# Will this change to a Trainium2 kernel pass its check?

The kernel runs 3 model parts in a row (fastc, vitl, phimoe) on the 8 cores of one Trainium2 chip. It is written with Tile and Bass and kept as a source tree under src/, which a build step joins into one file. The check builds it, runs it in the instruction-level simulator with the race detector on, and compares the outputs with a reference. The source before the change passes.

## The change

~~~diff
--- a/src/common/norm.py
+++ b/src/common/norm.py
@@ -8,7 +8,7 @@
         Buf(f"{tag}_cen", [P, chunks, n], BF16, first, last),
         Buf(f"{tag}_rstd", [P, n], F32, first, last),
     ]
-def feature_norm(k, tag, x, bank, mean, idle=(0, 4, 6), idle_bank=3, scaled=None):
+def feature_norm(k, tag, x, bank, mean, idle=(0, 4, 6), idle_bank=3, scaled=None, between=lambda: None):
     nc = k.nc
     xb, cen, rstd = (k.tile(f"{tag}_{s}") for s in ("xb", "cen", "rstd"))
     chunks, n = xb.shape[1], xb.shape[2]
@@ -24,12 +24,14 @@
         nc.scalar.copy(rstd[:], means)
         means = rstd[:]
     switch(k, LOGS)
-    for c in range(chunks + 1):
+    for c in range(chunks + 2):
         if c < chunks:
             nc.vector.tensor_tensor(cen[:, c, :], x[c], means, OP.subtract)
             nc.scalar.activation(xb[:, c, :], cen[:, c, :], ACT.Square)
-        if scaled and c:
-            nc.vector.tensor_scalar(scaled[0][:, c - 1, :], cen[:, c - 1, :], k.col(scaled[1], c - 1), None, OP.mult)
+        if c == 1:
+            between()
+        if scaled and c > 1:
+            nc.vector.tensor_scalar(scaled[0][:, c - 2, :], cen[:, c - 2, :], k.col(scaled[1], c - 2), None, OP.mult)
     warm(k, idle[1], idle_bank)
     ps = bank.next()
     for c in range(chunks):
--- a/src/fastc/config.py
+++ b/src/fastc/config.py
@@ -22,7 +22,7 @@
 W_F2DOWN = Weight("w_f2down", "fastc_w_f2down", HID, D, "rows", 4)
 FFN1 = dict(tag="f1", gain="g_f1", bias="b_f1", up=W_F1UP, b_up="b_f1up", down=W_F1DOWN, b_down="b_f1down", n=WIN)
 FFN2 = dict(tag="f2", gain="g_f2", bias="b_f2", up=W_F2UP, b_up="b_f2up", down=W_F2DOWN, n=OUT)
-EARLY = [("g_f1", 4), ("b_f1", 4), ("b_f1up", 16), ("b_f1down", 4), ("g_a", 4), ("b_a", 4), ("b_qk", 8), ("b_v", 1)]
+EARLY = [("g_f1", 4), ("b_f1", 4), ("b_f1up", 16), ("b_f1down", 4), ("g_a", 4), ("b_a", 4), ("b_v", 1)]
 LATE = [("b_o", 4), ("g_c", 4), ("b_c", 4), ("b_pw1", 8), ("taps", 36), ("g_dw", 4), ("b_dw", 4), ("b_pw2", 4), ("g_f2", 4), ("b_f2", 4), ("b_f2up", 16)]
 ALL8 = ("core_a", "core_b", "hbm")
 SHARDS = {"fastc_b_v": (ALL8,)}
--- a/src/fastc/ffn.py
+++ b/src/fastc/ffn.py
@@ -5,20 +5,23 @@
 from src.fastc import config as c
 def hidden(k, x, f, bank, ring, per_bank, between=lambda: None, idle=(0, 4, 6)):
     nc, n, tag = k.nc, f["n"], f["tag"]
-    h, hid = k.tile(f"h_{tag}"), k.tile(f"hid_{tag}")
-    cen, rstd = norm.feature_norm(k, tag, norm.chunks_of(x), bank, k.tile("mean512"), idle)
-    between()
-    norm.apply_features(k, cen, rstd[:], h, f["gain"], f["bias"])
+    h, hid, z, b = (k.tile(f"{s}_{tag}") for s in ("h", "hid", "z", "b"))
+    def ready():
+        between()
+        nc.vector.tensor_copy(h[:, :, n : n + 1].rearrange("p c o -> p (c o)"), k.cols(f["bias"], c.CH))
+    _, rstd = norm.feature_norm(k, tag, norm.chunks_of(x), bank, k.tile("mean512"), idle, scaled=(h[:, :, 0:n], f["gain"]), between=ready)
     switch(k, SILU)
-    for m in range(0, c.HID // 128, per_bank):
-        ps = ring.next()
-        group = range(m, min(m + per_bank, c.HID // 128))
-        for i in group:
-            at = (i - m) * n
-            held_weights(k, ps[:, at : at + n], f["up"], lambda j: h[:, j, :], i * 128, i * 128 + 128)
-        for i in group:
-            at = (i - m) * n
-            nc.scalar.activation(hid[:, i, :], ps[:, at : at + n], ACT.Silu, bias=k.col(f["b_up"], i))
+    ups = k.cols(f["b_up"], c.HID // 128)
+    for turn, m in enumerate(range(0, c.HID // 128, per_bank)):
+        count = min(per_bank, c.HID // 128 - m)
+        ps = ring.next()[:, 0 : count * (n + 1)].rearrange("p (m t) -> p m t", t=n + 1)
+        for i in range(count):
+            held_weights(k, ps[:, i, :], f["up"], lambda j: h[:, j, :], (m + i) * 128, (m + i) * 128 + 128)
+        bias, out = b[:, m : m + count], z[:, turn % 2, 0:count, :]
+        nc.vector.tensor_tensor(bias, ps[:, :, n : n + 1].rearrange("p m o -> p (m o)"), ups[:, m : m + count], OP.add)
+        nc.vector.tensor_tensor(out, ps[:, :, 0:n], rstd[:].unsqueeze(1).to_broadcast([128, count, n]), OP.mult)
+        for i in range(count):
+            nc.scalar.activation(hid[:, m + i, :], out[:, i, :], ACT.Silu, bias=bias[:, i : i + 1])
     switch(k, LOGS)
     return hid
 def residual(k, x, f):
--- a/src/fastc/load.py
+++ b/src/fastc/load.py
@@ -12,15 +12,16 @@
 def vectors(k, group, names, engine):
     get = lambda n: [(0, 0, params.whole(k.src(f"fastc_{n}")))]
     row = lambda n, col: (0, col, k.src(f"fastc_{n}").rearrange("(h d) -> h d", d=c.HEAD))
-    special = {"b_qk": [row("b_q", 0), row("b_k", c.HEAD)], "b_v": [row("b_v", 0), row("b_v", c.HEAD)], "taps": [(0, 0, k.src("fastc_taps").rearrange("j (c p) -> (j c) p", p=128))]}
+    special = {"b_v": [row("b_v", 0), row("b_v", c.HEAD)], "taps": [(0, 0, k.src("fastc_taps").rearrange("j (c p) -> (j c) p", p=128))]}
     params.load(k, group, names, {n: special[n] if n in special else get(n) for n, _ in names}, engine)
 def rows(k):
     for tile, name in (("b_row", "b_f2down"), ("g_out", "g_out"), ("b_out", "b_out")):
         k.stream.load([k.tile(tile)], [(k.tile(tile)[:], k.src(f"fastc_{name}").partition_broadcast(128))])
 def first_weights(k):
     c.W_F1UP.load(k, range(2))
+def second_weights(k):
+    c.W_F1UP.load(k, range(2, 4))
 def early_weights(k):
-    c.W_F1UP.load(k, range(2, 4))
     c.W_F1DOWN.load(k)
     for weight in (c.W_Q, c.W_K, c.W_V):
         weight.load(k)
--- a/src/fastc/plan.py
+++ b/src/fastc/plan.py
@@ -11,7 +11,11 @@
         Buf("x1", wide(c.WIN), F32, "f1", "mix"),
         Buf("x2", wide(c.WIN), F32, "mix", "conv"),
         Buf("x3", wide(c.OUT), F32, "conv", "leave"),
-        Buf("h_f1", wide(c.WIN), BF16, "f1", "f1"),
+        Buf("h_f1", wide(c.WIN + 1), BF16, "f1", "f1"),
+        Buf("z_f1", [P, 2, 2, c.WIN], F32, "f1", "f1"),
+        Buf("b_f1", [P, 16], F32, "f1", "f1"),
+        Buf("z_f2", [P, 2, 3, c.OUT], F32, "f2", "f2"),
+        Buf("b_f2", [P, 16], F32, "f2", "f2"),
         Buf("hid_f1", [P, c.HID // P, c.WIN], BF16, "f1", "f1"),
         Buf("h_own", wide(c.OWN), BF16, "qkv", "qkv"),
         Buf("cos_n", [P, 2, 2, 32], BF16, "start", "qkv"),
@@ -19,6 +23,8 @@
         Buf("cos_t", [P, 2, c.OWN], BF16, "f1", "qkv"),
         Buf("swap", [P, P], BF16, "f1", "qkv"),
         Buf("w_qk", [P, c.CH, 8, P], BF16, "f1", "qkv"),
+        Buf("bqk_row", [1, 8, P], BF16, "start", "qkv"),
+        Buf("ones_row", [1, c.OWN], BF16, "f1", "qkv"),
         Buf("qk", [P, 8, c.OWN], BF16, "qkv", "qkv"),
         Buf("qk_c", [P, 3, c.OWN], BF16, "qkv", "qkv"),
         Buf("qk_s", [P, 3, c.OWN], BF16, "qkv", "qkv"),
@@ -41,7 +47,7 @@
         Buf("tap_diag", [P, c.TAPS * c.CH, P], BF16, "f1", "conv"),
         Buf("conv", wide(c.OUT), F32, "conv", "conv"),
         Buf("act", wide(c.OUT), BF16, "conv", "conv"),
-        Buf("h_f2", wide(c.OUT), BF16, "f2", "f2"),
+        Buf("h_f2", wide(c.OUT + 1), BF16, "f2", "f2"),
         Buf("hid_f2", [P, c.HID // P, c.OUT], BF16, "f2", "v_in"),
         Buf("half_b", [P, c.CH], F32, "f1", "conv"),
         Buf("b_glu", [P, 2 * c.CH], F32, "mix", "conv"),
--- a/src/fastc/qkv.py
+++ b/src/fastc/qkv.py
@@ -1,6 +1,6 @@
 from src.common import norm
 from src.common.project import held_rows
-from src.common.types import ACT, OP, P
+from src.common.types import OP, P
 from src.fastc import config as c
 GROUPS = ((0, 3), (3, 6), (6, 8))
 PARTS = (("b", c.A, c.B), ("a", 0, c.A))
@@ -11,10 +11,11 @@
     nc.gpsimd.memset(k_aug[c.HEAD : c.HEAD + 1, :], 1.0)
     nc.gpsimd.memset(k.tile("v_ext")[:, :, c.HEAD : c.HEAD + 1], 1.0)
     nc.gpsimd.memset(k.tile("mix_nat")[:], 0.0)
+    nc.gpsimd.memset(k.tile("ones_row")[:], 1.0)
 def weights(k):
-    for at, w, copy in ((0, c.W_Q, k.nc.scalar.copy), (c.HEAD, c.W_K, k.nc.vector.tensor_copy)):
+    for at, w in ((0, c.W_Q), (c.HEAD, c.W_K)):
         src = k.tile(f"{w.name}0")[:].rearrange("p c (h d) -> p c h d", d=c.HEAD)
-        copy(k.tile("w_qk")[:, :, :, at : at + c.HEAD], src)
+        k.nc.gpsimd.tensor_copy(k.tile("w_qk")[:, :, :, at : at + c.HEAD], src)
 def landing(k):
     return [k.tile(n) for n in ("qk_got", "v_ext", "v_got_a")]
 def normed(k, x, bank):
@@ -32,34 +33,36 @@
     def products(lo, hi):
         ps = cut(ring.next(), hi - lo)
         for h in range(lo, hi):
-            held_rows(k, ps[:, h - lo, :], lambda j: w[:, j, h, :], lambda j: own[:, j, :], c.CH)
-        for h in range(lo, hi):
-            nc.scalar.activation(qk[:, h, :], ps[:, h - lo, :], ACT.Identity, bias=k.col("b_qk", h))
-    def turned(lo, hi):
+            for j in range(c.CH):
+                nc.tensor.matmul(ps[:, h - lo, :], lhsT=w[:, j, h, :], rhs=own[:, j, :], start=j == 0, stop=False)
+            nc.tensor.matmul(ps[:, h - lo, :], lhsT=k.tile("bqk_row")[:, h, :], rhs=k.tile("ones_row")[:], start=False, stop=True)
+        nc.scalar.copy(qk[:, lo:hi, :], ps)
+    def turned(lo, hi, copy):
         n = hi - lo
-        ps = cut(ring.next(), n)
-        nc.tensor.matmul(ps, lhsT=k.tile("swap")[:], rhs=qk[:, lo:hi, :], start=True, stop=True)
         wide = lambda i: table[:, i, :].unsqueeze(1).to_broadcast([P, n, c.OWN])
         nc.vector.tensor_tensor(qc[:, 0:n, :], qk[:, lo:hi, :], wide(0), OP.mult)
-        nc.vector.tensor_tensor(qs[:, 0:n, :], ps, wide(1), OP.mult)
-        nc.vector.tensor_tensor(out[:, lo:hi, :], qc[:, 0:n, :], qs[:, 0:n, :], OP.add)
-    def values(part, at, n):
+        nc.vector.tensor_tensor(qs[:, 0:n, :], qk[:, lo:hi, :], wide(1), OP.mult)
+        ps = cut(ring.next(), n)
+        nc.tensor.matmul(ps, lhsT=k.tile("eye")[:], rhs=qc[:, 0:n, :], start=True, stop=False)
+        nc.tensor.matmul(ps, lhsT=k.tile("swap")[:], rhs=qs[:, 0:n, :], start=False, stop=True)
+        copy(out[:, lo:hi, :], ps)
+    def values(part, at, n, copy):
         ps = ring_v.next()
         held_rows(k, ps[0:n, :], lambda j: own[:, j, at : at + n], lambda j: c.W_V.at(k, j, 0, c.D), c.CH)
-        nc.scalar.copy(k.tile(f"v_own_{part}")[:], ps[0:n, :])
+        copy(k.tile(f"v_own_{part}")[:], ps[0:n, :])
     products(*GROUPS[0])
     products(*GROUPS[1])
     tables()
-    turned(*GROUPS[0])
+    values(*PARTS[0], nc.vector.tensor_copy)
+    turned(*GROUPS[0], nc.scalar.copy)
     products(*GROUPS[2])
-    turned(*GROUPS[1])
-    values(*PARTS[0])
-    turned(*GROUPS[2])
-    values(*PARTS[1])
+    values(*PARTS[1], nc.scalar.copy)
+    turned(*GROUPS[1], nc.vector.tensor_copy)
+    turned(*GROUPS[2], nc.scalar.copy)
 def send(k):
     qk, v = k.tile("qk_own"), k.tile("v_ext")
     heads = lambda t: t[:].rearrange("p (s d) -> p s d", d=c.HEAD)
-    pairs = [(k.tile("qk_got")[:], qk[:]), (v[:, 2:10, 0 : c.HEAD], heads(k.tile("v_own_b"))), (k.tile("v_got_a")[:], heads(k.tile("v_own_a")))]
+    pairs = [(v[:, 2:10, 0 : c.HEAD], heads(k.tile("v_own_b"))), (k.tile("v_got_a")[:], heads(k.tile("v_own_a"))), (k.tile("qk_got")[:], qk[:])]
     k.exchange.turn_over(pairs, "R p S t -> S p R t")
 def place(k):
     v, got, qk = k.tile("v_ext"), k.tile("v_got_a"), k.tile("qk_got")
@@ -67,7 +70,8 @@
         for part, first, n in PARTS:
             start = c.FIRST_B if part == "b" else 0
             dst = k.tile(name)[0 : c.HEAD, start : start + 8 * n].rearrange("p (r t) -> p r t", t=n)
-            mark = k.nc.vector.tensor_copy(dst, qk[at : at + c.HEAD, :, first : first + n])
+            engine = k.nc.gpsimd if name == "q_aug" and part == "b" else k.nc.vector
+            mark = engine.tensor_copy(dst, qk[at : at + c.HEAD, :, first : first + n])
     src = got[:].rearrange("p (b r) d -> p b r d", r=4)
     for r in range(4):
         k.nc.gpsimd.tensor_copy(v[r * c.A : r * c.A + c.A, 0:2, 0 : c.HEAD], src[:, :, r, :])
--- a/src/fastc/rope.py
+++ b/src/fastc/rope.py
@@ -11,13 +11,16 @@
         copies.append((nat[0 : c.A, i, 0, :], src[bass.ds(pid * c.A, c.A), :]))
         copies.append((nat[:, i, 1, :], src[bass.ds(pid * c.B + c.FIRST_B, c.B), :]))
     k.stream.load([nat], copies)
+    row = k.tile("bqk_row")
+    part = lambda n: k.src(f"fastc_b_{n}").rearrange("(o h d) -> o h d", o=1, d=c.HEAD)
+    k.stream.load([row], [(row[:, :, 0 : c.HEAD], part("q")), (row[:, :, c.HEAD :], part("k"))])
 def copies(k):
     nc, nat, rep = k.nc, k.tile("cos_n"), k.tile("cos_r")
     swap_halves(k, k.tile("swap"), 32)
     for n, b in ((c.A, 0), (c.B, 1)):
         for g in range(4):
             nc.gpsimd.tensor_copy(rep[0:n, 0, b, g, :], nat[0:n, 0, b, :])
-            nc.gpsimd.tensor_scalar(rep[0:n, 1, b, g, :], nat[0:n, 1, b, :], 1.0 if g % 2 else -1.0, None, OP.mult)
+            nc.gpsimd.tensor_scalar(rep[0:n, 1, b, g, :], nat[0:n, 1, b, :], -1.0 if g % 2 else 1.0, None, OP.mult)
 def turn(k, ring):
     nc, rep, table = k.nc, k.tile("cos_r"), k.tile("cos_t")
     ps = ring.next(BF16)
--- a/src/schedule.py
+++ b/src/schedule.py
@@ -46,8 +46,9 @@
     f_load.vectors(k, "early", f_config.EARLY, k.nc.scalar)
     consts.make(k)
     k.stream.gate(f_load.turn_window(k, low))
+    f_load.second_weights(k)
+    f_rope.load(k)
     f_load.early_weights(k)
-    f_rope.load(k)
     v_load.first(k)
     f_load.vectors(k, "late", f_config.LATE, k.nc.sync)
     v_load.vectors(k)
--- a/src/vitl/leave.py
+++ b/src/vitl/leave.py
@@ -2,7 +2,11 @@
 from src.phimoe import config as p
 from src.vitl import config as c
 def next_layer(k):
-    gather.rows(k, [(k.tile("y1")[128 - p.SEQS :, :], k.tile("p_x"))])
+    x = k.tile("p_x")
+    k.exchange.open(x, parts=2)
+    for i in range(2):
+        at = slice(i * c.HALF, (i + 1) * c.HALF)
+        k.exchange.send([(x[:, :, at], k.tile("y1")[128 - p.SEQS :, at])], acquire=[x[:, :, at]], repeat="R p f -> S p R f")
 def send(k):
     for i in range(2):
         gather.rows(k, [(k.tile("y1")[:, i * c.HALF : (i + 1) * c.HALF], k.tile(f"y1_all{i}"))])
~~~

## Review

The change touches norm, config, ffn, load, plan, qkv, rope, schedule and leave. In which order does src/schedule.py open exchanges, loads and phases?

~~~text
$ cat -n src/schedule.py | sed -n '1,80p'
1	from contextlib import ExitStack
2	from src.common import consts
3	from src.common.arena import Ring
4	from src.common.context import Ctx
5	from src.common.params import turn
6	from src.common.tables import LOGS, SILU, switch
7	from src.common.warm import warm
8	from src.fastc import attend as f_attend
9	from src.fastc import config as f_config
10	from src.fastc import conv as f_conv
11	from src.fastc import ffn as f_ffn
12	from src.fastc import leave as f_leave
13	from src.fastc import load as f_load
14	from src.fastc import mix as f_mix
15	from src.fastc import plan as f_plan
16	from src.fastc import qkv as f_qkv
17	from src.fastc import rope as f_rope
18	from src.phimoe import attend as p_attend
19	from src.phimoe import leave as p_leave
20	from src.phimoe import load as p_load
21	from src.phimoe import plan as p_plan
22	from src.phimoe import prepare as p_prepare
23	from src.phimoe import qkv as p_qkv
24	from src.vitl import attend as v_attend
25	from src.vitl import fold as v_fold
26	from src.vitl import leave as v_leave
27	from src.vitl import load as v_load
28	from src.vitl import mix as v_mix
29	from src.vitl import mlp as v_mlp
30	from src.vitl import plan as v_plan
31	from src.vitl import qkv as v_qkv
32	STAGES = ["start", "f1", "qkv", "attn", "mix", "conv", "f2", "leave", "v_in", "v_attn", "v_mix", "v_up", "v_down", "v_leave", "p_in", "p_attn", "p_out"]
33	def run(tc, ins, outs):
34	    with ExitStack() as stack:
35	        bufs = consts.plan("start", "p_out") + f_plan.bufs() + v_plan.bufs() + p_plan.bufs()
36	        k = Ctx(tc, ins, outs, stack, bufs, STAGES)
37	        with tc.manual_schedule():
38	            fastc(k)
39	            vitl(k)
40	            phimoe(k)
41	def fastc(k):
42	    ar = k.arena
43	    low, high, one = Ring(ar, [0, 1, 2, 3]), Ring(ar, [4, 5, 6, 7]), Ring(ar, [7])
44	    f_load.first_weights(k)
45	    f_load.window(k)
46	    f_load.vectors(k, "early", f_config.EARLY, k.nc.scalar)
47	    consts.make(k)
48	    k.stream.gate(f_load.turn_window(k, low))
49	    f_load.early_weights(k)
50	    f_rope.load(k)
51	    v_load.first(k)
52	    f_load.vectors(k, "late", f_config.LATE, k.nc.sync)
53	    v_load.vectors(k)
54	    f_load.rows(k)
55	    f_conv.edges(k)
56	    ar.enter("f1")
57	    f_qkv.constants(k)
58	    k.exchange.open(*f_qkv.landing(k))
59	    f_rope.copies(k)
60	    hid = f_ffn.hidden(k, k.tile("x0"), f_config.FFN1, high, low, 2, lambda: turn(k, "early", high), (0, 4, 0))
61	    f_ffn.residual(k, k.tile("x0"), f_config.FFN1)
62	    f_qkv.weights(k)
63	    f_ffn.down(k, k.tile("x1"), f_config.FFN1, hid, high)
64	    ar.enter("qkv")
65	    f_qkv.normed(k, k.tile("x1"), high)
66	    f_qkv.project(k, low, high, lambda: f_rope.turn(k, low))
67	    f_qkv.send(k)
68	    turn(k, "late", low)
69	    turn(k, "vitl", low)
70	    warm(k, 10, 3)
71	    ar.enter("attn")
72	    k.stream.gate(f_qkv.place(k))
73	    f_load.late_weights(k)
74	    v_fold.weights(k)
75	    k.exchange.open(k.tile("mix_got"))
76	    f_attend.run(k)
77	    ar.enter("mix")
78	    f_mix.send(k)
79	    f_conv.diagonals(k)
80	    v_fold.biases(k, high)
~~~

What do open, send and turn_over in src/common/exchange.py do with parts, acquire and repeat, since the changed src/vitl/leave.py uses them?

~~~text
$ cat -n src/common/exchange.py | sed -n '1,23p'
1	from contextlib import ExitStack
2	from src.common.types import GROUPS
3	class Exchange:
4	    def __init__(self, tc):
5	        self.tc, self.stack, self.cc, self.landing, self.left, self.waits = tc, None, None, [], 0, []
6	    def open(self, *landing, parts=1):
7	        assert self.cc is None
8	        self.stack, self.landing, self.left = ExitStack(), [t[:] for t in landing], parts
9	        self.cc = self.stack.enter_context(self.tc.collective(replica_groups=GROUPS, shared_outs=self.landing, sems=parts))
10	    def everywhere(self, out, src, pattern):
11	        return self.send([(out, src)], repeat=pattern)
12	    def turn_over(self, pairs, pattern):
13	        return self.send(pairs, rearrange=pattern)
14	    def send(self, pairs, acquire=None, **how):
15	        recv = self.cc.sems[-self.left]
16	        inc = sum(self.cc.remote_dma_broadcast_einops(out, src, remote_sem=recv, **how) for out, src in pairs)
17	        self.waits.append((recv, inc, acquire or self.landing))
18	        self.left -= 1
19	        if not self.left:
20	            for sem, count, aps in self.waits:
21	                self.cc.wait_inc(sem, count, acquire=aps)
22	            self.stack.close()
23	            self.cc, self.waits = None, []
~~~

How does src/common/arena.py, which src/schedule.py imports, place tiles by phase in SBUF?

~~~text
$ cat -n src/common/arena.py | sed -n '1,66p'
1	from typing import NamedTuple
2	from src.common.types import F32, P, PSUM, width_of
3	SBUF_BYTES = 206 * 1024
4	BANK_BYTES = 2048
5	BANKS = 8
6	class Buf(NamedTuple):
7	    name: str
8	    shape: list
9	    dtype: object
10	    first: str
11	    last: str
12	    @property
13	    def nbytes(self):
14	        cells = 1
15	        for n in self.shape[1:]:
16	            cells *= n
17	        return -(-cells * width_of(self.dtype) // 32) * 32
18	def weight_bufs(w, first, last, dtype):
19	    each = lambda s, i: s if isinstance(s, str) else s[i]
20	    return [Buf(f"{w.name}{i}", w.shape(), dtype, each(first, i), each(last, i)) for i in range(w.pieces)]
21	def layout(bufs, stages):
22	    at = {s: i for i, s in enumerate(stages)}
23	    placed, where = [], {}
24	    order = sorted(bufs, key=lambda b: -b.nbytes * (1 + at[b.last] - at[b.first]))
25	    for b in order:
26	        lo, hi = at[b.first], at[b.last]
27	        assert lo <= hi, b
28	        busy = sorted((o, o + n) for o, n, f, l in placed if f <= hi and lo <= l)
29	        off = 0
30	        for start, end in busy:
31	            if off + b.nbytes <= start:
32	                break
33	            off = max(off, end)
34	        assert off + b.nbytes <= SBUF_BYTES, f"no room for {b.name}: {off} + {b.nbytes}"
35	        assert b.name not in where, b.name
36	        placed.append((off, b.nbytes, lo, hi))
37	        where[b.name] = off
38	    return where
39	class Arena:
40	    def __init__(self, tc, stack, bufs, stages):
41	        self.bufs = {b.name: b for b in bufs}
42	        self.where = layout(bufs, stages)
43	        self.sbuf = stack.enter_context(tc.tile_pool(name="arena", bufs=1))
44	        self.psum = stack.enter_context(tc.tile_pool(name="banks", bufs=1, space=PSUM))
45	        self.live, self.order, self.now = {}, list(stages), 0
46	    def enter(self, stage):
47	        assert self.order.index(stage) >= self.now, stage
48	        self.now = self.order.index(stage)
49	    def tile(self, name):
50	        b = self.bufs[name]
51	        span = self.order.index(b.first), self.order.index(b.last)
52	        assert span[0] <= self.now <= span[1], f"{name} used in stage {self.order[self.now]}, planned {b.first} to {b.last}"
53	        if name not in self.live:
54	            self.live[name] = self.sbuf.tile(b.shape, b.dtype, name=name, tag=name, offset=self.where[name])
55	        return self.live[name]
56	    def banks(self, first, count=1, dtype=F32):
57	        cols = count * BANK_BYTES // width_of(dtype)
58	        tag = f"bank{first}x{count}{dtype}"
59	        return self.psum.tile([P, cols], dtype, name=tag.replace(".", "_"), tag=tag, offset=first * BANK_BYTES)
60	class Ring:
61	    def __init__(self, arena, firsts, width=1):
62	        self.arena, self.firsts, self.width, self.turn = arena, list(firsts), width, 0
63	    def next(self, dtype=F32):
64	        first = self.firsts[self.turn % len(self.firsts)]
65	        self.turn += 1
66	        return self.arena.banks(first, self.width, dtype)
~~~

The lines showed that Exchange.send calls wait_inc for all parts when the last one is sent, that open asserts no other collective is open, and that layout refuses overflow. What do src/vitl/leave.py and src/common/gather.py send before the change?

~~~text
$ grep -rnE 'p_x|y1|vx_all|gather|HALF|x_all|exchange\.' src
src/vitl/mix.py:7:    k.exchange.turn_over([(got[:], k.tile("v_mix")[:])], "R p (S t) -> S p R t")
src/vitl/mix.py:11:        at = slice(i * c.HALF, i * c.HALF + c.HALF)
src/vitl/config.py:2:D, HALF, HID, HEAD = 1024, 512, 4096, 64
src/vitl/config.py:3:CH, IN = D // 128, HALF // 128
src/vitl/mlp.py:15:    nc, hid, res, y1 = k.nc, k.tile("v_hid"), k.tile("v_res"), k.tile("y1")
src/vitl/mlp.py:23:        nc.vector.scalar_tensor_tensor(y1[:, at], ps[half][:], 1.0 / c.GATE, res[:, at], OP.mult, OP.add)
src/vitl/plan.py:12:        Buf("vx_n", [P, c.HALF], BF16, "v_in", "v_in"),
src/vitl/plan.py:14:        Buf("vx_all", [P, 8, c.IN, c.OWN], BF16, "leave", "v_in"),
src/vitl/plan.py:26:        Buf("y1", [P, c.D], BF16, "v_down", "p_out"),
src/vitl/plan.py:27:        Buf("y1_all0", [P, 8, c.HALF], BF16, "v_down", "p_out"),
src/vitl/plan.py:28:        Buf("y1_all1", [P, 8, c.HALF], BF16, "v_down", "p_out"),
src/vitl/leave.py:1:from src.common import gather
src/vitl/leave.py:5:    gather.rows(k, [(k.tile("y1")[128 - p.SEQS :, :], k.tile("p_x"))])
src/vitl/leave.py:8:        gather.rows(k, [(k.tile("y1")[:, i * c.HALF : (i + 1) * c.HALF], k.tile(f"y1_all{i}"))])
src/vitl/leave.py:9:        gather.store(k, k.outs[1][:, i * c.HALF : (i + 1) * c.HALF], k.tile(f"y1_all{i}"))
src/vitl/qkv.py:13:    nc, xn, own, al = k.nc, k.tile("vx_n"), k.tile("vx_own"), k.tile("vx_all")
src/vitl/qkv.py:21:        k.exchange.send([(al[:, :, at, :], own[:, at, :])], acquire=[al[:, :, at, :]], repeat="R p c t -> S p R c t")
src/vitl/qkv.py:23:    nc, al, w, v = k.nc, k.tile("vx_all"), k.tile("vw_qkv"), k.tile("v_ext2")
src/schedule.py:58:    k.exchange.open(*f_qkv.landing(k))
src/schedule.py:75:    k.exchange.open(k.tile("mix_got"))
src/schedule.py:94:    k.exchange.open(k.tile("vx_all"), parts=2)
src/schedule.py:113:    k.exchange.open(k.tile("v_got"))
src/schedule.py:144:    k.exchange.open(k.tile("p_all"))
src/common/gather.py:3:    k.exchange.open(*[a for _, a in pairs])
src/common/gather.py:4:    k.exchange.send([(a[:], own) for own, a in pairs], repeat="R p f -> S p R f")
src/phimoe/config.py:2:D, HALF, HEAD, GROUPS, PAST = 2048, 1024, 128, 4, 256
src/phimoe/config.py:3:CH, IN = D // 128, HALF // 128
src/phimoe/plan.py:13:        Buf("p_x", [c.SEQS, 8, c.HALF], BF16, "v_down", "p_out"),
src/phimoe/plan.py:14:        Buf("p_xn", [c.SEQS, c.HALF], BF16, "p_in", "p_in"),
src/phimoe/plan.py:28:        Buf("p_own", [c.OWN, c.HALF], F32, "p_attn", "p_out"),
src/phimoe/leave.py:4:    nc, x, own = k.nc, k.tile("p_x")[:, 7, :], k.tile("p_own")
src/phimoe/leave.py:5:    for at in range(0, c.HALF, 512):
src/phimoe/leave.py:15:        nc.vector.tensor_tensor(part[:, at : at + 512], ps[0 : c.OWN, :], own[:, at % c.HALF : at % c.HALF + 512], OP.add)
src/phimoe/leave.py:19:    k.exchange.turn_over([(dst, k.tile("p_part")[:])], "R b (S f) -> S R b f")
src/phimoe/leave.py:24:    k.exchange.open(y)
src/phimoe/leave.py:25:    k.exchange.everywhere(y[:], own[:], "R b f -> S b R f")
src/phimoe/qkv.py:5:    nc, x, xn, h = k.nc, k.tile("p_x")[:, 7, :], k.tile("p_xn"), k.tile("p_h")
src/fastc/mix.py:12:    k.exchange.turn_over(pairs, "R p S t -> S p R t")
src/fastc/config.py:11:HALF = WIN // 2
src/fastc/plan.py:8:        Buf("x_tok", [c.HALF, 2, c.D], BF16, "start", "start"),
(46 lines in all)
~~~

The lines of src/schedule.py showed k.stream.gate between the turned window and the early weights. How does src/common/stream.py order loads, count increments and gate, since the change moves loads around the gate?

~~~text
$ cat -n src/common/stream.py | sed -n '1,40p'
1	from concourse import mybir
2	from src.common.types import P
3	LANES = 12
4	SYNC = mybir.DependencyInfo(mybir.DependencyClass.Sync, mybir.DependencyReason.DATA)
5	class Stream:
6	    def __init__(self, tc):
7	        self.tc, self.nc, self.turn, self.after = tc, tc.nc, 0, None
8	        self.lanes = [tc.alloc_semaphore(f"stream{i}") for i in range(LANES)]
9	    def gate(self, inst):
10	        self.after = inst
11	    def load(self, tiles, copies, engine=None):
12	        engine = engine or self.nc.sync
13	        lane = self.lanes[self.turn % LANES]
14	        self.turn += 1
15	        done = {}
16	        with self.tc.tile_critical(name=f"load_{tiles[0].tensor.name if hasattr(tiles[0], 'tensor') else self.turn}", done=done) as section:
17	            for dst, src in copies:
18	                engine.dma_start(dst, src).then_inc(lane, 16)
19	            done[(lane, 16 * len(copies))] = [t[:] for t in tiles]
20	        if self.after is not None:
21	            self.tc.add_manual_dep(section, self.after.ins.name, SYNC, reason="stream gate")
22	class Weight:
23	    def __init__(self, name, source, rows, cols, axis="cols", pieces=1, part=P):
24	        self.name, self.source, self.axis, self.pieces, self.part = name, source, axis, pieces, part
25	        self.chunks, self.cols = rows // part, cols
26	        self.step = (cols if axis == "cols" else self.chunks) // pieces
27	    def shape(self):
28	        return [self.part, self.chunks, self.step] if self.axis == "cols" else [self.part, self.step, self.cols]
29	    def load(self, k, which=None):
30	        src = k.src(self.source).rearrange("(c p) n -> p c n", p=self.part)
31	        for i in range(self.pieces) if which is None else which:
32	            at = slice(i * self.step, (i + 1) * self.step)
33	            tile = k.tile(f"{self.name}{i}")
34	            k.stream.load([tile], [(tile[:], src[:, :, at] if self.axis == "cols" else src[:, at, :])])
35	    def at(self, k, chunk, lo, hi):
36	        if self.axis == "cols":
37	            i = lo // self.step
38	            return k.tile(f"{self.name}{i}")[:, chunk, lo - i * self.step : hi - i * self.step]
39	        i = chunk // self.step
40	        return k.tile(f"{self.name}{i}")[:, chunk - i * self.step, lo:hi]
~~~

Lines 26 to 28 of src/vitl/plan.py and 13 of src/phimoe/plan.py match the new slices. The hazards are shifted stream lanes, size-one rearrange, two-part exchange, gpsimd order and PSUM width. What widths does src/fastc/config.py set?

~~~text
$ cat -n src/fastc/config.py | sed -n '1,28p'
1	from src.common.stream import Weight
2	D, HID, HEADS, HEAD = 512, 2048, 8, 64
3	CH = D // 128
4	TOKENS, A, B, HALO, TAPS = 1280, 32, 128, 4, 9
5	FIRST_B = 8 * A
6	OWN = A + B
7	WIN_A, WIN_B = A + 2 * HALO, B + 2 * HALO
8	WIN = WIN_A + WIN_B
9	B0 = WIN_A
10	OUT = WIN - 2 * HALO
11	HALF = WIN // 2
12	SCALE = 0.125
13	W_F1UP = Weight("w_f1up", "fastc_w_f1up", D, HID, "cols", 4)
14	W_F1DOWN = Weight("w_f1down", "fastc_w_f1down", HID, D, "rows", 4)
15	W_Q = Weight("w_q", "fastc_w_q", D, D)
16	W_K = Weight("w_k", "fastc_w_k", D, D)
17	W_V = Weight("w_v", "fastc_w_v", D, D)
18	W_O = Weight("w_o", "fastc_w_o", D, D)
19	W_PW1 = Weight("w_pw1", "fastc_w_pw1", D, 2 * D)
20	W_PW2 = Weight("w_pw2", "fastc_w_pw2", D, D)
21	W_F2UP = Weight("w_f2up", "fastc_w_f2up", D, HID, "cols", 4)
22	W_F2DOWN = Weight("w_f2down", "fastc_w_f2down", HID, D, "rows", 4)
23	FFN1 = dict(tag="f1", gain="g_f1", bias="b_f1", up=W_F1UP, b_up="b_f1up", down=W_F1DOWN, b_down="b_f1down", n=WIN)
24	FFN2 = dict(tag="f2", gain="g_f2", bias="b_f2", up=W_F2UP, b_up="b_f2up", down=W_F2DOWN, n=OUT)
25	EARLY = [("g_f1", 4), ("b_f1", 4), ("b_f1up", 16), ("b_f1down", 4), ("g_a", 4), ("b_a", 4), ("b_qk", 8), ("b_v", 1)]
26	LATE = [("b_o", 4), ("g_c", 4), ("b_c", 4), ("b_pw1", 8), ("taps", 36), ("g_dw", 4), ("b_dw", 4), ("b_pw2", 4), ("g_f2", 4), ("b_f2", 4), ("b_f2up", 16)]
27	ALL8 = ("core_a", "core_b", "hbm")
28	SHARDS = {"fastc_b_v": (ALL8,)}
~~~

Lines 4 to 10 give WIN 176, OUT 168 and OWN 160, so 2 times 177 and 3 times 169 stay under the 512 F32 columns of a 2048-byte bank. Shifted stream lanes are open: which lines of docs describe tile_critical and its done counts?

~~~text
$ grep -rnE 'tile_critical|done=|done \{|critical section' docs
(library or docs, not printed)
~~~

The grep pointed to docs/trainium-docs/programming-models/02-tile.md for sections with done. What do they require when two sections share one semaphore, and what else must hold for sections with done?

~~~text
$ cat -n docs/trainium-docs/programming-models/02-tile.md | sed -n '134,170p'
(library or docs, not printed)
~~~

For sections with done=, line 157 has an increment on a listed semaphore held until the count of the section before is complete. The loads of stream.py are such sections with local DMAs, so a shifted lane does not mix counts. The rotation signs remain open: what does src/fastc/rope.py build before the change?

~~~text
$ cat -n src/fastc/rope.py | sed -n '1,28p'
1	from concourse import bass
2	from src.common.consts import swap_halves
3	from src.common.types import BF16, OP
4	from src.fastc import config as c
5	def load(k):
6	    nat = k.tile("cos_n")
7	    pid = k.nc.sync.partition_id()
8	    copies = []
9	    for i, name in enumerate(("cos", "sin")):
10	        src = k.src(f"fastc_{name}")
11	        copies.append((nat[0 : c.A, i, 0, :], src[bass.ds(pid * c.A, c.A), :]))
12	        copies.append((nat[:, i, 1, :], src[bass.ds(pid * c.B + c.FIRST_B, c.B), :]))
13	    k.stream.load([nat], copies)
14	def copies(k):
15	    nc, nat, rep = k.nc, k.tile("cos_n"), k.tile("cos_r")
16	    swap_halves(k, k.tile("swap"), 32)
17	    for n, b in ((c.A, 0), (c.B, 1)):
18	        for g in range(4):
19	            nc.gpsimd.tensor_copy(rep[0:n, 0, b, g, :], nat[0:n, 0, b, :])
20	            nc.gpsimd.tensor_scalar(rep[0:n, 1, b, g, :], nat[0:n, 1, b, :], 1.0 if g % 2 else -1.0, None, OP.mult)
21	def turn(k, ring):
22	    nc, rep, table = k.nc, k.tile("cos_r"), k.tile("cos_t")
23	    ps = ring.next(BF16)
24	    for i in range(2):
25	        for b, n, at in ((0, c.A, 0), (1, c.B, c.A)):
26	            out = ps[:, i * c.OWN + at : i * c.OWN + at + n]
27	            nc.tensor.transpose(out, rep[0:n, i, b, :, :].rearrange("p g d -> p (g d)"), k.tile("eye")[0:n, 0:n])
28	    nc.vector.tensor_copy(table[:].rearrange("p i t -> p (i t)"), ps[:, 0 : 2 * c.OWN])
~~~

Line 20 has sign plus for odd groups, and the change flips it. The flip is right where swap exchanges groups symmetrically; that is open: what matrix does swap_halves in src/common/consts.py build, and on which engine?

~~~text
$ cat -n src/common/consts.py | sed -n '1,26p'
1	from concourse.masks import make_identity
2	from src.common.arena import Buf
3	from src.common.types import BF16, F32, P
4	def plan(first, last):
5	    return [
6	        Buf("eye", [P, P], BF16, first, last),
7	        Buf("eye32", [P, P], F32, first, last),
8	        Buf("mean512", [P, P], BF16, first, last),
9	        Buf("zero", [P, 512], BF16, first, last),
10	        Buf("eps5", [P, 1], F32, first, last),
11	        Buf("shift", [P, 4], BF16, first, last),
12	        Buf("eps6", [P, 1], F32, first, last),
13	    ]
14	def make(k):
15	    nc = k.nc
16	    make_identity(nc, k.tile("eye32")[:])
17	    nc.vector.tensor_copy(k.tile("eye")[:], k.tile("eye32")[:])
18	    nc.vector.memset(k.tile("mean512")[:], 1.0 / 512)
19	    nc.vector.memset(k.tile("zero")[:], 0.0)
20	    nc.vector.memset(k.tile("eps5")[:], 1e-5)
21	    nc.vector.memset(k.tile("eps6")[:], 1e-6)
22	def swap_halves(k, out, half):
23	    eye = k.tile("eye")
24	    view = lambda t: t[:].rearrange("p (g two h) -> p g two h", two=2, h=half)
25	    for a, b in ((0, 1), (1, 0)):
26	        k.nc.vector.tensor_copy(view(out)[:, :, a, :], view(eye)[:, :, b, :])
~~~

Lines 22 to 26 build a symmetric exchange of 32-row halves from eye, so the flipped signs are right. The size-one merge of strided columns is open: do lines under src already merge a strided axis with an axis of size one in a slice?

~~~text
$ grep -rnE ': ?[a-z0-9]* ?\+ 1\].*rearrange|: *1\].*rearrange|, 0:1|rearrange\([^)]*\([a-z] [a-z0-9]+\)"\)' src
src/vitl/mix.py:31:        nc.tensor.transpose(ps[:, 0:128], hn[:, j * 128 : j * 128 + 128], k.tile("eye")[:])
src/vitl/mix.py:33:            nc.scalar.activation(h[:, j, :], ps[:, 0:128], ACT.Identity, bias=k.col("v_b_m", j), scale=k.col("v_g_m", j))
src/vitl/mix.py:35:            nc.vector.tensor_scalar(h[:, j, :], ps[:, 0:128], k.col("v_g_m", j), k.col("v_b_m", j), OP.mult, OP.add)
src/vitl/qkv.py:19:    nc.vector.tensor_copy(own[:].rearrange("p c t -> p (c t)"), ps[:, 0:512])
src/common/warm.py:4:        k.nc.tensor.matmul(ps[:], lhsT=zero[:, 0:128], rhs=zero[:], start=True, stop=True)
src/common/attention.py:144:        self.f.up("attn_rec", nc.vector.reciprocal(rec, o[:, :, D : D + 1].rearrange("p b o -> p (b o)")))
src/phimoe/leave.py:26:    nc.sync.dma_start(out=k.outs[2][:, :], in_=y[:].rearrange("b r f -> b (r f)"))
src/phimoe/prepare.py:10:        nc.vector.tensor_copy(kt[:, b : b + 4, :].rearrange("p b n -> p (b n)"), ps[:])
src/phimoe/attend.py:10:    nc.vector.tensor_copy(st[:].rearrange("p i r -> p (i r)"), ps[:, 0 : 2 * c.ROWS])
src/phimoe/attend.py:15:    nc.tensor.matmul(rows[0 : c.ROWS, new], lhsT=q[:].rearrange("p b g -> p (b g)"), rhs=k.tile("p_k")[:], start=True, stop=True)
src/phimoe/attend.py:33:    nc.vector.tensor_copy(pt[:, 0:2, :].rearrange("p i r -> p (i r)"), ps[:, 0 : 2 * r])
src/phimoe/load.py:18:        ("p_first", first[bass.ds(pid, 1), :].rearrange("o e -> (o e)").partition_broadcast(128)),
src/phimoe/qkv.py:34:        nc.tensor.matmul(ps[0:n, 0:128], lhsT=h[:, j, :], rhs=c.W_V.at(k, j, 0, 128), start=j == 0, stop=j == c.CH - 1)
src/phimoe/qkv.py:35:    nc.scalar.copy(k.tile("p_vn")[:], ps[0:n, 0:128])
src/fastc/rope.py:27:            nc.tensor.transpose(out, rep[0:n, i, b, :, :].rearrange("p g d -> p (g d)"), k.tile("eye")[0:n, 0:n])
src/fastc/rope.py:28:    nc.vector.tensor_copy(table[:].rearrange("p i t -> p (i t)"), ps[:, 0 : 2 * c.OWN])
src/fastc/conv.py:13:    row = table[bass.ds(pid, 1), :].rearrange("o e -> (o e)").partition_broadcast(128)
~~~

attention.py line 144 already merges a strided column of size one the same way, so that hazard closes. For the strided p_x destination, the vx_all send at src/vitl/qkv.py line 21 is a precedent. GpSimd now writes part b of q_aug: how does the raw section in src/common/attention.py list tiles and wait for its inputs?

~~~text
$ cat -n src/common/attention.py | sed -n '28,98p'
28	            self.s += [(u, qb, i) for qb in range(size // QB) for i in range(len(self.pieces))]
29	            self.ts += [(u, b, min(b + per, self.blocks)) for b in range(0, self.blocks, per)]
30	            self.vs += [(u, qb) for qb in range(size // QB)]
31	            for after, items in ((self.after_s, self.s), (self.after_t, self.ts), (self.after_v, self.vs)):
32	                after.append(len(items))
33	    def run(self):
34	        f, done = self.f, {}
35	        keys, _ = order(self.ops(len(self.slots)), HOP)
36	        f.enter(NAMES)
37	        with self.k.tc.tile_critical(name="attention", done=done):
38	            for kind, i in keys:
39	                getattr(self, kind)(i)
40	            tiles = [t for h in self.heads for t in h[:2]] + [*self.bufs.values(), *self.also]
41	            tiles += [self.k.tile("eye"), *self.slots, *self.t_ring, self.o, self.r]
42	            f.close(done, "attn_evac", tiles)
43	    def ops(self, slots):
44	        out, n, last_piece = [], len(self.units), len(self.pieces) - 1
45	        add = lambda *a: out.append(Op(*a))
46	        for i, (_, _, piece) in enumerate(self.s):
47	            width = self.pieces[piece][1]
48	            add("score", i, "pe", width * 0.52, 3, [("top", i - slots)])
49	            add("top", i, "dve", 65 + width * 1.04 + 190 * (0 < piece == last_piece), 1, [("score", i)])
50	        for i, (u, b0, b1) in enumerate(self.ts):
51	            size = self.units[u][2]
52	            add("t", i, "pe", (b1 - b0) * size * 0.53, 0, [("copy", u), ("exp", i - 2)])
53	            free = [("values", self.after_v[u - 2] - 1)] if u > 1 else []
54	            add("exp", i, "act", 70 + (b1 - b0) * size * 0.84, 1, [("t", i), *free])
55	        for i, (u, _) in enumerate(self.vs):
56	            add("values", i, "pe", self.blocks * 35, 4, [("exp", self.after_t[u] - 1), ("norm", u - 1)])
57	        for u, (_, _, size) in enumerate(self.units):
58	            g, last = divmod(u, self.h)
59	            add("row", u, "pe", size * 0.5, 1, [("top", self.after_s[u] - 1), ("copy", u - 1), ("evac", self.turned(u) - 1)])
60	            add("copy", u, "act", 160 + size * 0.85, 0, [("row", u)])
61	            add("norm", u, "dve", 280 + size * 0.5, 0, [("values", self.after_v[u] - 1), ("turn", g - 2)])
62	            if last == self.h - 1:
63	                add("turn", g, "pe", size * 0.5, 2, [("norm", u), ("evac", g - 1), ("copy", min(u + 2, n - 1))])
64	                add("evac", g, "act", 160 + size * 0.85, 2, [("turn", g)])
65	        return out
66	    def turned(self, u):
67	        return max(0, u - 2) // self.h
68	    def score(self, count):
69	        u, qb, i = self.s[count]
70	        (h, at, _), (start, width) = self.units[u], self.pieces[i]
71	        q, kk, _ = self.heads[h]
72	        slot = self.slots[count % len(self.slots)]
73	        self.f.wait(self.nc.tensor, "attn_reduced", count - len(self.slots) + 1)
74	        for a in range(0, width, 512):
75	            w = min(512, width - a)
76	            mm = self.nc.tensor.matmul(slot[:, a : a + w], lhsT=q[:, at + qb * QB : at + qb * QB + QB], rhs=kk[:, start + a : start + a + w], start=True, stop=True)
77	        self.f.up("attn_scored", mm)
78	    def top(self, count):
79	        nc, many, part = self.nc, len(self.pieces) > 1, self.bufs.get("part")
80	        u, qb, i = self.s[count]
81	        slot, width = self.slots[count % len(self.slots)], self.pieces[i][1]
82	        col = self.neg(u, qb)
83	        self.f.wait(nc.vector, "attn_scored", count + 1)
84	        part = many and part[:, (self.after_v[u] - qb) % 2, :]
85	        out = part[:, i : i + 1] if many else col
86	        self.f.up("attn_reduced", nc.vector.tensor_reduce(out, slot[:, 0:width], AX.X, OP.max, negate=not many))
87	        if many and i == len(self.pieces) - 1:
88	            self.f.wait(nc.vector, "attn_reduced", count + 1)
89	            red = nc.vector.tensor_reduce(col, part[:, 0 : len(self.pieces)], AX.X, OP.max, negate=True)
90	            self.f.up("attn_topped", red)
91	    def neg(self, u, qb):
92	        col = self.after_v[u - 1] * (u > 0) + qb
93	        return self.bufs["negmax"][:, col : col + 1]
94	    def row(self, u):
95	        nc = self.nc
96	        if len(self.pieces) > 1:
97	            self.f.wait(nc.tensor, "attn_topped", self.after_v[u])
98	        else:
~~~

attention.py lines 68 to 76 read q through matmul operands, for which, in a section with done= as here, page 02-tile.md line 153 has Tile add the wait on earlier work, so the GpSimd copy into q_aug is ordered. Open remain the remote-send limits, the p_x partition count and the memory plans. Does the changed kernel pass the check?

## Verdict

1. The change scales the FFN product by rstd after the matmul, adds bias rows by matmul, rotates before swapping, reorders loads and sends, and splits the p_x exchange.
2. PSUM: config.py lines 4 to 10 give 2 x (176 + 1) = 354 and 3 x (168 + 1) = 507 F32 columns, under 512. The early turn takes the bank between means and variance, as Ring gives a new one.
3. FFN algebra: the column holding the bias yields W times bias, unscaled; b_up is added to it. The lag of two in norm.py still writes all four chunks.
4. Rotation: swap_halves (consts.py 22 to 26) is symmetric, so multiplying before the swap needs the flipped signs, which rope.py gets.
5. Streams: bqk_row shifts the 12 lanes; by 02-tile.md line 157 the increments of these done= sections on a listed lane wait for the previous section's count, so counts do not mix.
6. Rearrange with a size-one axis: attention.py line 144 already does it.
7. p_x: two slots with an acquire each, as at vitl/qkv.py line 21. Library limits on strided destinations were not shown: open, likely harmless.
8. q_aug from GpSimd: attention.py line 76 reads it by operand; Tile adds the wait.
9. SBUF: the memory plans were not read in full, so this stays open at low weight.
10. The heaviest risk is step 7; it likely holds.

Forecast: passes.

## The check

~~~text
tile_stack_fastc_vitl_phimoe.py: 43 modules, 1586 lines
Relative error of output 0 in the simulator: 3.855e-03
Relative error of output 1 in the simulator: 4.753e-03
Relative error of output 2 in the simulator: 5.989e-03
1 passed
~~~

## What the pass rests on

The check printed 1 passed, with relative errors of 3.855e-03, 4.753e-03 and 5.989e-03. The split p_x exchange carries the order in its acquire list. Which half of p_x does src/phimoe/qkv.py read first, and by which engine?

~~~text
$ cat -n src/phimoe/qkv.py | sed -n '1,35p'
1	from src.common import norm
2	from src.common.types import OP, P
3	from src.phimoe import config as c
4	def normed(k, ring):
5	    nc, x, xn, h = k.nc, k.tile("p_x")[:, 7, :], k.tile("p_xn"), k.tile("p_h")
6	    norm.row_apply(k, xn[:], x, norm.row_stats(k, "pn", x, k.tile("eps6")))
7	    ps = ring.next()
8	    n = c.OWN
9	    for j in range(c.IN):
10	        nc.tensor.matmul(ps[:, j * n : j * n + n], lhsT=xn[:, j * 128 : j * 128 + 128], rhs=k.tile("p_pick")[:], start=True, stop=True)
11	    wide = lambda name: k.cols(name, c.CH).unsqueeze(2).to_broadcast([P, c.CH, n])
12	    for half in range(2):
13	        at = slice(half * c.IN, half * c.IN + c.IN)
14	        nc.vector.tensor_tensor(h[:, at, :], ps[:, 0 : c.IN * n].rearrange("p (j t) -> p j t", t=n), wide("p_g_a")[:, at, :], OP.mult)
15	        nc.vector.tensor_tensor(h[:, at, :], h[:, at, :], wide("p_b_a")[:, at, :], OP.add)
16	def project(k, ring):
17	    nc, h, qk = k.nc, k.tile("p_h"), k.tile("p_qk")
18	    n = c.OWN
19	    ps = ring.next()
20	    for g in range(c.GROUPS + 1):
21	        w, at = (c.W_Q, g * 128) if g < c.GROUPS else (c.W_K, 0)
22	        for j in range(c.CH):
23	            nc.tensor.matmul(ps[:, g * n : g * n + n], lhsT=w.at(k, j, at, at + 128), rhs=h[:, j, :], start=j == 0, stop=j == c.CH - 1)
24	    nc.vector.tensor_copy(qk[:], ps[:, 0 : qk.shape[1]])
25	    turned = ring.next()
26	    nc.tensor.matmul(turned[:, 0 : qk.shape[1]], lhsT=k.tile("p_turn")[:], rhs=qk[:], start=True, stop=True)
27	    q = turned[:, 0 : c.ROWS].rearrange("p (g b) -> p b g", b=n)
28	    nc.vector.tensor_copy(k.tile("p_q")[:], q)
29	    nc.vector.tensor_copy(k.tile("p_k")[:], turned[:, c.ROWS : c.ROWS + n])
30	def values(k, ring):
31	    nc, h, n = k.nc, k.tile("p_h"), c.OWN
32	    ps = ring.next()
33	    for j in range(c.CH):
34	        nc.tensor.matmul(ps[0:n, 0:128], lhsT=h[:, j, :], rhs=c.W_V.at(k, j, 0, 128), start=j == 0, stop=j == c.CH - 1)
35	    nc.scalar.copy(k.tile("p_vn")[:], ps[0:n, 0:128])
~~~

src/phimoe/qkv.py line 6 reads all of row 7 of p_x through row_stats, and src/common/norm.py line 67 (before the change) does so per 512 columns on DVE, first half first. Does the kernel still pass when both acquire lists name the second half?

Each send of next_layer in src/vitl/leave.py announces its arrivals with an acquire of the half of p_x that it fills. On this core a later read of the acquired half waits for the arrivals. With both lists naming columns 512 to 1023, neither list names what bn_stats reads in columns 0 to 511 in src/common/norm.py line 67, so it should read p_x before or while the peers write it. Sends, counts and slots stay as they were.

~~~diff
--- a/src/vitl/leave.py
+++ b/src/vitl/leave.py
@@ -6,7 +6,7 @@
     k.exchange.open(x, parts=2)
     for i in range(2):
         at = slice(i * c.HALF, (i + 1) * c.HALF)
-        k.exchange.send([(x[:, :, at], k.tile("y1")[128 - p.SEQS :, at])], acquire=[x[:, :, at]], repeat="R p f -> S p R f")
+        k.exchange.send([(x[:, :, at], k.tile("y1")[128 - p.SEQS :, at])], acquire=[x[:, :, c.HALF :]], repeat="R p f -> S p R f")
 def send(k):
     for i in range(2):
         gather.rows(k, [(k.tile("y1")[:, i * c.HALF : (i + 1) * c.HALF], k.tile(f"y1_all{i}"))])
~~~

The build should pass and the run should fail on p_x in the first half of row 7: likely an uninitialized or conflicting read at bn_stats in norm.py line 67, else a RaceCondition between that read and the remote write.

~~~text
tile_stack_fastc_vitl_phimoe.py: 43 modules, 1586 lines
E   concourse.bass_interp.WorkerFailure: Worker process crashed during simulation: 2 (exit code 1), 5 (exit code 1)
E   Worker 2 raised RuntimeError: Attempt to read data for sbuf tensor p_x_3160 (id: 181) accessed memory that's potentially conflicting with
E     - vw_up1_1581 (debug: Some(OpDebugInfo(OpDebugInfoData { op_name: None, tensorizer_id: None, filename: Some("tile_stack_fastc_vitl_phimoe.py"), lineno: Some(72), bass_funcname: Some("common_arena__Arena.tile"), kernel_name: Some("test_tile_stack_fastc_vitl_phimoe:timed_kernel"), 
E    [len(self.mem_ids) = 208]
E   caused by RuntimeError: in instruction I-3254: OpDebugInfo(OpDebugInfoData { op_name: None, tensorizer_id: None, filename: Some("tile_stack_fastc_vitl_phimoe.py"), lineno: Some(581), bass_funcname: Some("common_norm__row_stats"), kernel_name: Some("test_tile_stack_fastc_vitl_phimoe:timed_kernel"), 
E   (The other workers' errors are in this exception's `raised`, and on stderr.)
1 failed
~~~

## Why

In src/vitl/leave.py the changed next_layer sends p_x in two halves on two semaphores, each with an acquire of the half it fills. That version passed. With both acquire lists naming columns 512 onward, and sends and counts untouched, worker 2 (core 1) failed in row_stats of src/common/norm.py: its read of p_x found bytes potentially conflicting with vw_up1. This bears out the acquire of the first half; no run isolates the second half, the rewritten FFN, the rotation in src/fastc/qkv.py or the reordered loads.

In these runs the read of p_x in row_stats failed where the acquire lists left out the first half, and held where they together covered all its columns, as the source's single send also did by defaulting to the whole landing.

Read before the verdict: src/schedule.py:1-80, src/common/exchange.py:1-23, src/common/arena.py:1-66, src/common/stream.py:1-40, src/fastc/config.py:1-28, docs/trainium-docs/programming-models/02-tile.md:134-170, src/fastc/rope.py:1-28, src/common/consts.py:1-26, src/common/attention.py:28-98.
